# Will this change to a Trainium2 kernel pass its check?

The kernel runs 3 model parts in a row (ast, sdxl, stablelm) on the 8 cores of one Trainium2 chip. It is written with Tile and Bass and kept as a source tree under src/, which a build step joins into one file. The check builds it, runs it in the instruction-level simulator with the race detector on, and compares the outputs with a reference. The source before the change passes.

## The change

~~~diff
--- a/src/ast/layer.py
+++ b/src/ast/layer.py
@@ -24,7 +24,7 @@
     for i in range(LAYERS):
         x = p.x_in if i == 0 else p.x
         if i == 0:
-            qkv(k, p, i, x, lambda: (warm(), p.early.turn(k.arena.banks[0])), first_steps)
+            qkv(k, p, i, x, lambda: (warm(5), p.early.turn(k.arena.banks[0])), first_steps)
         else:
             qkv(k, p, i, x, warm, lambda: memory.turn(k, sdxl))
         v_bias = lambda u, i=i: p.cols.by_layer("b_v", i, u)[:HEAD]
--- /dev/null
+++ b/src/common/versions.py
@@ -0,0 +1,32 @@
+def versions(k, cond, more, less):
+    nc, ex = k.nc, k.exchange
+    slots = k.arena.banks
+    engines = ((k.pe, nc.tensor), (k.act, nc.scalar), (k.dve, nc.vector), (k.pool, nc.gpsimd))
+    def tallies():
+        return [t for t, _ in engines] + k.stream.sems + [*k.loads.values(), *ex.arrivals.values(), *ex.departures.values()]
+    before = {t: (t.at, dict(t.seen)) for t in tallies()}
+    due, credits = dict(ex.due), [list(s.credits) for s in slots]
+    with nc.If(cond):
+        more()
+    after, left = {t: (t.at, t.seen) for t in tallies()}, [s.credits for s in slots]
+    for t in tallies():
+        t.at, t.seen = before.get(t, (0, {}))
+        t.seen = dict(t.seen)
+    ex.due = due
+    for slot, c in zip(slots, credits):
+        slot.credits = c
+    with nc.Else():
+        less()
+        for t, eng in engines:
+            missing = after[t][0] - t.at
+            assert missing >= 0
+            if missing:
+                t.wait(eng, t.at)
+                eng.sem_inc(t.sem, missing)
+                t.at += missing
+    for t in tallies():
+        assert t.at == after[t][0], t.sem
+        t.seen = {e: min(m, after[t][1].get(e, 0)) for e, m in t.seen.items()}
+    for slot, c in zip(slots, left):
+        slot.credits = c
+
--- a/src/schedule.py
+++ b/src/schedule.py
@@ -4,9 +4,10 @@
 from src.common.chip import rank_of
 from src.common.consts import identity
 from src.common.core import Core
-from src.common.dims import ACTF, BF16, TOKENS
+from src.common.dims import ACTF, BF16, DIE, TOKENS
 from src.common.norm import NormBuffers
 from src.common.section import hand_over, section
+from src.common.versions import versions
 from src.sdxl import layer as sdxl
 from src.sdxl import memory
 from src.sdxl import plan as sdxl_plan
@@ -33,12 +34,13 @@
         a.cols.load(nc.scalar)
         nc.scalar.preload_act_table(ACTF.Exp)
         q.load_table(k)
+        second = nc.partition_id([nc.tensor.engine, nc.vector.engine, nc.gpsimd.engine, nc.scalar.engine]) >= DIE
         k.start_warm()
         identity(k)
         k.norm.start(k)
         memory.constants(k, s)
-        def warm():
-            k.warm(8, k.arena.banks[2])
+        def warm(n=8):
+            k.warm(n, k.arena.banks[2])
         def more_loads():
             s.cols.load(nc.sync)
             q.cols.load(nc.sync)
@@ -53,7 +55,8 @@
     store(tc, outs[1][:, :], y1_all[:TOKENS, :])
     store(tc, outs[0][:, :], y0_all[:TOKENS, :])
     with section(k, "lm", apart=q.rows):
-        lm.attend(k, q)
+        k.exchange.drain()
+        versions(k, second, lambda: lm.attend(k, q, True), lambda: lm.attend(k, q, False))
         for t, _, _ in rows_out:
             hand_over(k, q.rows[t], f"lm_y{t}", ranks=(0,), eng=nc.gpsimd if t == 1 else nc.scalar)
         k.exchange.drain()
--- a/src/stablelm/attention.py
+++ b/src/stablelm/attention.py
@@ -3,18 +3,20 @@
 from src.stablelm.heads import unite
 from src.stablelm.output import add_pair, share_mix
 CHUNKS = ((0, 0), (LOCAL, PART), (288, 0), (480, 0))
-def score(k, p, h, t):
+def score(k, p, h, t, far):
     nc, bank = k.nc, k.arena.banks[(0, 1, 5)[(2 * h + t) % 3]]
     k.act.wait(nc.tensor, p.turned["q", h])
     bank.claim(nc.tensor)
     q, near = p.Q[:, h, t * PART : (t + 1) * PART], (t + 1) * PART
     nc.tensor.matmul(bank.ap[:PART, :near], lhsT=q, rhs=p.K[:, h, :near], start=True, stop=False)
-    nc.tensor.matmul(bank.ap[:PART, near - PART : near], lhsT=k.ident[:, :PART], rhs=p.masks[:, 0, :PART], start=False, stop=True)
-    tally, mark = p.got["lm_K"]
-    tally.wait(nc.tensor, mark)
-    ins = nc.tensor.matmul(bank.ap[:PART, near : near + LOCAL], lhsT=q, rhs=p.K_far[:, h, :], start=True, stop=True)
+    ins = nc.tensor.matmul(bank.ap[:PART, near - PART : near], lhsT=k.ident[:, :PART], rhs=p.masks[:, 0, :PART], start=False, stop=True)
+    if far:
+        tally, mark = p.got["lm_K"]
+        tally.wait(nc.tensor, mark)
+        ins = nc.tensor.matmul(bank.ap[:PART, near : near + LOCAL], lhsT=q, rhs=p.K_far[:, h, :], start=True, stop=True)
     k.pe.wait(nc.vector, k.pe.tick(ins))
-    k.dve.tick(nc.vector.tensor_reduce(p.nmb[:PART, h, t : t + 1], bank.ap[:PART, : near + LOCAL], axis=AXIS.X, op=ALU.max, negate=True))
+    src = bank.ap[:PART, : near + LOCAL * far]
+    k.dve.tick(nc.vector.tensor_reduce(p.nmb[:PART, h, t : t + 1], src, axis=AXIS.X, op=ALU.max, negate=True))
     bank.give(k.dve)
     p.maxima[h] = k.dve.at
 def row(k, p, h):
@@ -28,7 +30,7 @@
     k.pe.wait(nc.scalar, k.pe.tick(ins))
     p.rows_done[h] = k.act.tick(nc.scalar.copy(p.Q[HEAD : HEAD + 1, h, :], out[:, :LOCAL]))
     bank.give(k.act)
-def probs(k, p, h):
+def probs(k, p, h, has_far):
     nc, pt = k.nc, p.PT[h % 2]
     k.act.wait(nc.tensor, p.rows_done[h])
     q, ident, mask = p.Q[:, h, :], k.ident[:, :PART], p.masks[:, 1, :PART]
@@ -42,25 +44,27 @@
     k.pe.wait(nc.scalar, k.pe.tick(ins))
     pt.claim(nc.scalar)
     n = LOCAL + PART
-    k.act.tick(nc.scalar.activation(pt.ap[:PART, :n], near.ap[:PART, :n], ACTF.Exp, scale=SCALE))
+    p.probs_done[h] = k.act.tick(nc.scalar.activation(pt.ap[:PART, :n], near.ap[:PART, :n], ACTF.Exp, scale=SCALE))
     near.give(k.act)
+    if not has_far:
+        return
     far.claim(nc.tensor)
     for c in range(2):
         ins = nc.tensor.matmul(far.ap[:PART, c * LOCAL : (c + 1) * LOCAL], lhsT=p.K_far[:, h, c * PART : (c + 1) * PART], rhs=q, start=True, stop=True)
     k.pe.wait(nc.scalar, k.pe.tick(ins))
     p.probs_done[h] = k.act.tick(nc.scalar.activation(pt.ap[:PART, n : n + 2 * LOCAL], far.ap[:PART, : 2 * LOCAL], ACTF.Exp, scale=SCALE))
     far.give(k.act)
-def values(k, p, h):
+def values(k, p, h, far):
     nc, width = k.nc, HEAD + 1
     k.act.wait(nc.tensor, p.probs_done[h])
     bank, pt = k.arena.banks[6], p.PT[h % 2]
     bank.claim(nc.tensor)
-    if h == 0:
+    if h == 0 and far:
         tally, mark = p.got["lm_V"]
         tally.wait(nc.tensor, mark)
     for t in range(2):
         out = bank.ap[:PART, (2 * (h % 2) + t) * width : (2 * (h % 2) + t + 1) * width]
-        chunks = [n for n in range(4) if n != 1 or t == 1]
+        chunks = [n for n in range(4 if far else 2) if n != 1 or t == 1]
         for n in chunks:
             col = CHUNKS[n][0] + t * PART - CHUNKS[n][1]
             v = (p.V, p.V_far)[n // 2][:, n % 2, h, :width]
@@ -100,14 +104,14 @@
         k.act.tick(nc.scalar.activation(dst, out[:, :LOCAL], ACTF.Identity, bias=bias))
         bank.give(k.act)
     share_mix(k, p, b)
-def attention(k, p):
+def attention(k, p, far):
     nc = k.nc
     p.maxima, p.rows_done, p.probs_done, p.divided = {}, {}, {}, {}
     k.pool.wait(nc.tensor, k.pool.at)
     steps = [(h, t) for h in range(HEADS) for t in range(2)]
     def scores(n=1, warm=0):
         for step in steps[:n]:
-            score(k, p, *step)
+            score(k, p, *step, far)
             k.warm(warm, k.arena.banks[6])
         del steps[:n]
     scores(3, warm=1)
@@ -115,21 +119,21 @@
     scores(3)
     for h in range(HEADS):
         if h == 0:
-            probs(k, p, 0)
+            probs(k, p, 0, far)
             row(k, p, 1)
             unite(k, p, *p.lag)
         elif h + 1 < HEADS:
             row(k, p, h + 1)
         if h > 0:
-            probs(k, p, h)
+            probs(k, p, h, far)
         scores()
         if h > 0:
-            values(k, p, h - 1)
+            values(k, p, h - 1, far)
         scores()
         if h > 2 and h % 2 == 1:
             turn(k, p, h // 2 - 1)
     k.warm(2, k.arena.banks[0])
-    values(k, p, HEADS - 1)
+    values(k, p, HEADS - 1, far)
     add_pair(k, p, 0, 0)
     turn(k, p, PAIRS - 1)
     for g in (1, 2):
--- a/src/stablelm/layer.py
+++ b/src/stablelm/layer.py
@@ -59,7 +59,7 @@
         k.pool.tick(k.nc.gpsimd.memset(pt.ap[PART:P], 0.0))
     qkv(k, p)
     k.warm(3, k.arena.banks[5])
-def attend(k, p):
-    attention(k, p)
+def attend(k, p, far):
+    attention(k, p, far)
     output.project(k, p)
 
~~~

## Review

Nothing has been printed yet beyond the diff, which branches the lm attention on partition_id and edits tally marks in src/common/versions.py. Which files does src/ hold, so that the tallies, exchange and stream can be found?

~~~text
$ wc -l src/*
     1 src/NAME
    23 src/ast/attention.py
    11 src/ast/config.py
    47 src/ast/layer.py
    83 src/ast/mlp.py
    90 src/ast/plan.py
   206 src/build.py
   110 src/common/arena.py
   284 src/common/attend.py
    14 src/common/chip.py
    68 src/common/consts.py
    39 src/common/core.py
    16 src/common/dims.py
    79 src/common/exchange.py
    61 src/common/heads.py
   112 src/common/mlp.py
    87 src/common/norm.py
   115 src/common/qkv.py
    59 src/common/residual.py
    26 src/common/section.py
   102 src/common/stream.py
    26 src/common/tally.py
    36 src/main.py
    69 src/schedule.py
    12 src/sdxl/config.py
   148 src/sdxl/cross_attention.py
    24 src/sdxl/layer.py
    88 src/sdxl/memory.py
   100 src/sdxl/mlp.py
    71 src/sdxl/plan.py
    37 src/sdxl/self_attention.py
   136 src/stablelm/attention.py
    16 src/stablelm/config.py
    98 src/stablelm/heads.py
    42 src/stablelm/inputs.py
    64 src/stablelm/layer.py
    68 src/stablelm/output.py
   109 src/stablelm/plan.py
    49 src/stablelm/weights.py
  2826 total
~~~

The listing showed 39 files, with src/common/tally.py at 26 lines. What do the tally fields at and seen, which the new versions function rewrites, and the wait method do?

~~~text
$ cat -n src/common/tally.py | sed -n '1,26p'
1	class Tally:
2	    def __init__(self, tc, name):
3	        self.sem = tc.alloc_semaphore(name)
4	        self.at = 0
5	        self.seen = {}
6	    def tick(self, ins, by=1):
7	        ins.then_inc(self.sem, by)
8	        self.at += by
9	        return self.at
10	    def expect(self, by):
11	        self.at += by
12	        return self.at
13	    def wait(self, eng, mark):
14	        if mark > self.seen.get(eng.engine, 0):
15	            eng.wait_ge(self.sem, mark)
16	            self.seen[eng.engine] = mark
17	class Slot:
18	    def __init__(self, ap):
19	        self.ap = ap
20	        self.credits = []
21	    def claim(self, eng):
22	        for tally, mark in self.credits:
23	            tally.wait(eng, mark)
24	        self.credits = []
25	    def give(self, tally, mark=None):
26	        self.credits.append((tally, tally.at if mark is None else mark))
~~~

The listing showed src/common/exchange.py at 79 lines. What do due, arrivals and departures hold there, which the new versions function saves and restores, and what does drain do?

~~~text
$ cat -n src/common/exchange.py | sed -n '1,79p'
1	from concourse import bass
2	from src.common.chip import ARMS, ENGINES, FAR, NEAR, place_of, rank_of
3	from src.common.dims import CORES, DIE
4	from src.common.tally import Tally
5	PORTS = 32
6	class Exchange:
7	    def __init__(self, k):
8	        self.k, self.nc = k, k.nc
9	        self.arrivals, self.departures = {}, {}
10	        self.due = {}
11	    def arrived(self, name):
12	        if name not in self.arrivals:
13	            self.arrivals[name] = Tally(self.k.tc, f"arrived_{name}")
14	        return self.arrivals[name]
15	    def sent(self, name):
16	        if name not in self.departures:
17	            self.departures[name] = Tally(self.k.tc, f"sent_{name}")
18	        return self.departures[name]
19	    def left(self, name):
20	        return self.sent(name), self.sent(name).at
21	    def send(self, name, plan, distances=range(CORES), ends=None):
22	        ends = ends or (lambda d: name)
23	        near, far = [d for d in distances if d < DIE], [d for d in distances if d >= DIE]
24	        if far:
25	            groups = ((NEAR, near), (FAR, far))
26	        elif len(near) > 1:
27	            groups = ((NEAR, near[0::2]), (FAR, near[1::2]))
28	        else:
29	            groups = ((NEAR, near), (FAR, near))
30	        for d in distances:
31	            self.arrived(ends(d))
32	            self.due[ends(d)] = self.due.get(ends(d), 0) + ENGINES * sum(d in group for _, group in groups)
33	        counts, idle = set(), []
34	        for arm in self.nc.gpsimd.switch_core_id(n=ARMS):
35	            me = rank_of(arm)
36	            transfers = []
37	            for mask, group in groups:
38	                pieces = []
39	                for d in group:
40	                    moves = plan(me, me ^ d)
41	                    end = dict(write_sem=self.arrived(ends(d)).sem, **place_of(arm, me ^ d))
42	                    moves = [m for src, dst in moves for m in cut(src, dst)]
43	                    if near == [d]:
44	                        moves = split(moves)[groups.index((mask, group))]
45	                    elif mask == FAR:
46	                        moves = moves[len(moves) // 2 :] + moves[: len(moves) // 2]
47	                    pieces += [([src], [bass.Dst(dst, **end)]) for src, dst in moves]
48	                if pieces:
49	                    transfers.append(bass.RemoteDMATransfer(dma_engine_mask=mask, pieces=pieces))
50	            if transfers:
51	                self.nc.gpsimd.remote_dma_fused(transfers, local_sem=self.sent(name).sem)
52	                counts.add(ENGINES * len(transfers))
53	            else:
54	                idle.append(rank_of(arm))
55	        assert len(counts) == 1, (name, counts)
56	        if idle:
57	            for arm in self.nc.gpsimd.switch_core_id(n=ARMS):
58	                if rank_of(arm) in idle:
59	                    self.nc.gpsimd.sem_inc(self.sent(name).sem, max(counts))
60	        self.sent(name).expect(counts.pop())
61	    def got(self, name):
62	        return self.arrived(name), self.arrived(name).expect(self.due.pop(name))
63	    def drain(self, *names):
64	        for name, tally in self.departures.items():
65	            if not names or name in names:
66	                tally.wait(self.nc.gpsimd, tally.at)
67	def split(moves):
68	    pairs = len(moves) // 2 * 2
69	    out = [moves[0:pairs:2], moves[1:pairs:2]]
70	    for src, dst in moves[pairs:]:
71	        half = src.shape[0] // 2
72	        out[0].append((src[:half], dst[:half]))
73	        out[1].append((src[half:], dst[half:]))
74	    return out
75	def cut(src, dst):
76	    side = dst if "SB" in str(dst.space) else src
77	    first, n = side.start_partition(), side.shape[0]
78	    edges = [0] + [e for e in range(1, n) if (first + e) % PORTS == 0] + [n]
79	    return [(src[a:z], dst[a:z]) for a, z in zip(edges, edges[1:])]
~~~

The listing showed src/stablelm/attention.py at 136 lines. Which waits and ticks does the old lm attention issue on each engine, before the change splits it by the far flag?

~~~text
$ cat -n src/stablelm/attention.py | sed -n '1,80p'
1	from src.common.dims import ACTF, ALU, AXIS, BF16, HEAD, SCALE
2	from src.stablelm.config import HEADS, LOCAL, PAIRS, PART
3	from src.stablelm.heads import unite
4	from src.stablelm.output import add_pair, share_mix
5	CHUNKS = ((0, 0), (LOCAL, PART), (288, 0), (480, 0))
6	def score(k, p, h, t):
7	    nc, bank = k.nc, k.arena.banks[(0, 1, 5)[(2 * h + t) % 3]]
8	    k.act.wait(nc.tensor, p.turned["q", h])
9	    bank.claim(nc.tensor)
10	    q, near = p.Q[:, h, t * PART : (t + 1) * PART], (t + 1) * PART
11	    nc.tensor.matmul(bank.ap[:PART, :near], lhsT=q, rhs=p.K[:, h, :near], start=True, stop=False)
12	    nc.tensor.matmul(bank.ap[:PART, near - PART : near], lhsT=k.ident[:, :PART], rhs=p.masks[:, 0, :PART], start=False, stop=True)
13	    tally, mark = p.got["lm_K"]
14	    tally.wait(nc.tensor, mark)
15	    ins = nc.tensor.matmul(bank.ap[:PART, near : near + LOCAL], lhsT=q, rhs=p.K_far[:, h, :], start=True, stop=True)
16	    k.pe.wait(nc.vector, k.pe.tick(ins))
17	    k.dve.tick(nc.vector.tensor_reduce(p.nmb[:PART, h, t : t + 1], bank.ap[:PART, : near + LOCAL], axis=AXIS.X, op=ALU.max, negate=True))
18	    bank.give(k.dve)
19	    p.maxima[h] = k.dve.at
20	def row(k, p, h):
21	    nc = k.nc
22	    bank = k.arena.banks[7]
23	    k.dve.wait(nc.tensor, p.maxima[h])
24	    bank.claim(nc.tensor)
25	    out = bank.ap[HEAD : HEAD + 1]
26	    for t in range(2):
27	        ins = nc.tensor.matmul(out[:, t * PART : (t + 1) * PART], lhsT=p.nmb[:PART, h, t : t + 1], rhs=k.ident[:PART, :PART], start=True, stop=True)
28	    k.pe.wait(nc.scalar, k.pe.tick(ins))
29	    p.rows_done[h] = k.act.tick(nc.scalar.copy(p.Q[HEAD : HEAD + 1, h, :], out[:, :LOCAL]))
30	    bank.give(k.act)
31	def probs(k, p, h):
32	    nc, pt = k.nc, p.PT[h % 2]
33	    k.act.wait(nc.tensor, p.rows_done[h])
34	    q, ident, mask = p.Q[:, h, :], k.ident[:, :PART], p.masks[:, 1, :PART]
35	    near, far = k.arena.banks[2 + h % 2], k.arena.banks[4]
36	    near.claim(nc.tensor)
37	    nc.tensor.matmul(near.ap[:PART, :LOCAL], lhsT=p.K[:, h, :PART], rhs=q, start=True, stop=False)
38	    nc.tensor.matmul(near.ap[:PART, :PART], lhsT=ident, rhs=mask, start=False, stop=True)
39	    last = near.ap[:PART, LOCAL : LOCAL + PART]
40	    nc.tensor.matmul(last, lhsT=p.K[:, h, PART:], rhs=q[:, PART:], start=True, stop=False)
41	    ins = nc.tensor.matmul(last, lhsT=ident, rhs=mask, start=False, stop=True)
42	    k.pe.wait(nc.scalar, k.pe.tick(ins))
43	    pt.claim(nc.scalar)
44	    n = LOCAL + PART
45	    k.act.tick(nc.scalar.activation(pt.ap[:PART, :n], near.ap[:PART, :n], ACTF.Exp, scale=SCALE))
46	    near.give(k.act)
47	    far.claim(nc.tensor)
48	    for c in range(2):
49	        ins = nc.tensor.matmul(far.ap[:PART, c * LOCAL : (c + 1) * LOCAL], lhsT=p.K_far[:, h, c * PART : (c + 1) * PART], rhs=q, start=True, stop=True)
50	    k.pe.wait(nc.scalar, k.pe.tick(ins))
51	    p.probs_done[h] = k.act.tick(nc.scalar.activation(pt.ap[:PART, n : n + 2 * LOCAL], far.ap[:PART, : 2 * LOCAL], ACTF.Exp, scale=SCALE))
52	    far.give(k.act)
53	def values(k, p, h):
54	    nc, width = k.nc, HEAD + 1
55	    k.act.wait(nc.tensor, p.probs_done[h])
56	    bank, pt = k.arena.banks[6], p.PT[h % 2]
57	    bank.claim(nc.tensor)
58	    if h == 0:
59	        tally, mark = p.got["lm_V"]
60	        tally.wait(nc.tensor, mark)
61	    for t in range(2):
62	        out = bank.ap[:PART, (2 * (h % 2) + t) * width : (2 * (h % 2) + t + 1) * width]
63	        chunks = [n for n in range(4) if n != 1 or t == 1]
64	        for n in chunks:
65	            col = CHUNKS[n][0] + t * PART - CHUNKS[n][1]
66	            v = (p.V, p.V_far)[n // 2][:, n % 2, h, :width]
67	            ins = nc.tensor.matmul(out, lhsT=pt.ap[:, col : col + PART], rhs=v, start=n == 0, stop=n == chunks[-1])
68	    m = k.pe.tick(ins)
69	    pt.give(k.pe)
70	    if h % 2 == 0:
71	        return
72	    k.pe.wait(nc.vector, m)
73	    b = h // 2
74	    src = bank.ap[:PART, : 4 * width].rearrange("t (h q e) -> t h q e", h=2, q=2)
75	    rec = p.recs[:PART, b % 2, :].rearrange("t (h q) -> t h q", h=2)
76	    k.dve.wait(nc.vector, k.dve.tick(nc.vector.reciprocal(rec, src[:, :, :, HEAD])))
77	    for side in range(2):
78	        wide = rec[:, side, :].unsqueeze(2).to_broadcast([PART, 2, HEAD])
79	        k.dve.tick(nc.vector.tensor_tensor(p.mix[:PART, :, 2 * b + side, :], src[:, side, :, :HEAD], wide, op=ALU.mult))
80	    bank.give(k.dve)
~~~

Lines 32, 43 and 69 of src/stablelm/attention.py show PT slots that are claimed on the scalar engine and given to k.pe; the new function saves credits of k.arena.banks. Do lines 81 to 136 claim more objects of this kind, and what clears them?

~~~text
$ cat -n src/stablelm/attention.py | sed -n '80,136p'
80	    bank.give(k.dve)
81	    p.divided[b] = k.dve.at
82	def turn(k, p, b):
83	    nc, last = k.nc, b == PAIRS - 1
84	    k.dve.wait(nc.tensor, p.divided[b])
85	    bank = k.arena.banks[6]
86	    bank.claim(nc.tensor)
87	    out = bank.ap.bitcast(BF16)[:, 2 * 4 * (HEAD + 1) :]
88	    for t in range(2):
89	        src = p.mix[:PART, t, 2 * b : 2 * b + 2, :].rearrange("t h e -> t (h e)")
90	        ins = nc.tensor.transpose(out[:, t * PART : (t + 1) * PART], src, k.ident[:PART, :PART])
91	    m = k.pe.tick(ins)
92	    n = 2 * PAIRS + b
93	    bias, dst = p.bias[:, n : n + 1], p.mixT[:, b, :]
94	    if last:
95	        k.pe.wait(nc.vector, m)
96	        k.dve.tick(nc.vector.tensor_scalar(dst, out[:, :LOCAL], bias, None, ALU.add))
97	        bank.give(k.dve)
98	    else:
99	        k.pe.wait(nc.scalar, m)
100	        k.act.tick(nc.scalar.activation(dst, out[:, :LOCAL], ACTF.Identity, bias=bias))
101	        bank.give(k.act)
102	    share_mix(k, p, b)
103	def attention(k, p):
104	    nc = k.nc
105	    p.maxima, p.rows_done, p.probs_done, p.divided = {}, {}, {}, {}
106	    k.pool.wait(nc.tensor, k.pool.at)
107	    steps = [(h, t) for h in range(HEADS) for t in range(2)]
108	    def scores(n=1, warm=0):
109	        for step in steps[:n]:
110	            score(k, p, *step)
111	            k.warm(warm, k.arena.banks[6])
112	        del steps[:n]
113	    scores(3, warm=1)
114	    row(k, p, 0)
115	    scores(3)
116	    for h in range(HEADS):
117	        if h == 0:
118	            probs(k, p, 0)
119	            row(k, p, 1)
120	            unite(k, p, *p.lag)
121	        elif h + 1 < HEADS:
122	            row(k, p, h + 1)
123	        if h > 0:
124	            probs(k, p, h)
125	        scores()
126	        if h > 0:
127	            values(k, p, h - 1)
128	        scores()
129	        if h > 2 and h % 2 == 1:
130	            turn(k, p, h // 2 - 1)
131	    k.warm(2, k.arena.banks[0])
132	    values(k, p, HEADS - 1)
133	    add_pair(k, p, 0, 0)
134	    turn(k, p, PAIRS - 1)
135	    for g in (1, 2):
136	        add_pair(k, p, 0, g)
~~~

A Slot clears its credits at claim and gains them at give. Where in src/ are Slot objects made, and where are their credits touched?

~~~text
$ grep -rnE 'Slot\(|credits|\bPT\b|\.PT\[' src
src/sdxl/plan.py:36:        self.Q, self.K, self.V, self.PT, self.mixn, self.mix_in = ast.Q, ast.K, ast.V, ast.PT, ast.mixn, ast.mix_in
src/sdxl/plan.py:54:        self.acts = [Slot(a.shared(f"act{i}", [P, UNIT], BF16)[:]) for i in range(2)]
src/common/arena.py:94:        self.banks = [Slot(self.psum[:, i, :]) for i in range(8)]
src/common/tally.py:20:        self.credits = []
src/common/tally.py:22:        for tally, mark in self.credits:
src/common/tally.py:24:        self.credits = []
src/common/tally.py:26:        self.credits.append((tally, tally.at if mark is None else mark))
src/common/attend.py:34:        self.Q, self.K, self.V, self.mixT, self.PT, self.mixn = p.Q, p.K, p.V, p.mixT, p.PT, p.mixn
src/common/attend.py:37:        self.turn_bank = Slot(self.r_bank.ap[:HEAD])
src/common/attend.py:38:        self.turn_bank.credits = list(self.r_bank.credits)
src/common/attend.py:111:        self.r_bank.credits += self.turn_bank.credits
src/common/attend.py:174:        self.PT[u % 2].claim(nc.scalar)
src/common/attend.py:182:        self.exp((u, c), ins, bank, bank.ap[:, :UNIT], self.PT[u % 2].ap[:, c, :])
src/common/attend.py:190:        self.exp((u, tb, half), ins, bank, src, self.PT[u % 2].ap[:, 3 * half : 3 * half + 3, tb * P : (tb + 1) * P])
src/common/attend.py:197:        lhsT, v = self.PT[u % 2].ap[:, c, tb * P : (tb + 1) * P], self.V[:, c // 3, u, c % 3, : HEAD + 1]
src/common/attend.py:223:                self.PT[u % 2].give(k.pe)
src/common/attend.py:227:        self.PT[u % 2].give(self.k.pe)
src/ast/plan.py:71:        self.mixn = [Slot(a.shared(f"mixn{i}", [P, 3, HEAD], BF16)[:]) for i in range(2)]
src/ast/plan.py:72:        self.PT = [Slot(a.shared(f"PT{i}", [P, 6, UNIT], BF16)[:]) for i in range(2)]
src/stablelm/layer.py:58:    for pt in p.PT:
src/stablelm/plan.py:45:        self.PT = [Slot(a.shared(f"lm_PT{i}", [P, 7 * PART], BF16)[:]) for i in range(2)]
src/stablelm/attention.py:32:    nc, pt = k.nc, p.PT[h % 2]
src/stablelm/attention.py:56:    bank, pt = k.arena.banks[6], p.PT[h % 2]
~~~

PT0 and PT1 of the lm stage are Slots made at line 45 of src/stablelm/plan.py, apart from k.arena.banks (line 94 of src/common/arena.py), so versions leaves their credits alone; the hazards to weigh are stale PT credits, marks of one branch used by the other, sends under a branch, and unwritten far bytes. What does output.py issue and mutate in attend?

~~~text
$ cat -n src/stablelm/output.py | sed -n '1,68p'
1	from src.common.dims import ALU, DIE, P
2	from src.stablelm.config import OUT, OWN_COLS, PAIRS, ROWS
3	from src.stablelm.weights import chunk
4	def share_mix(k, p, b):
5	    for tally in (k.dve, k.act):
6	        tally.wait(k.nc.gpsimd, tally.at)
7	    k.exchange.send(f"lm_mix{b}", lambda me, to: [(p.mixT[:, b, :], p.mix_all[:, me % DIE, b, :])], distances=range(DIE))
8	    p.got["lm_mix", b] = k.exchange.got(f"lm_mix{b}")
9	def groups(k):
10	    half, (first, n) = OWN_COLS // 2, ROWS[1]
11	    halves = [slice(0, half), slice(half, OWN_COLS)]
12	    rest = [(slice(j * n, (j + 1) * n), first, n, cols) for j, cols in enumerate(halves)]
13	    banks = [k.arena.banks[i] for i in (0, 1, 5)]
14	    return list(zip(banks, [[(slice(0, P), 0, P, cols)] for cols in halves] + [rest]))
15	def add_pair(k, p, b, g):
16	    nc, (bank, parts) = k.nc, groups(k)[g]
17	    if b == 0:
18	        bank.claim(nc.tensor)
19	    tally, mark = p.got["lm_mix", b]
20	    tally.wait(nc.tensor, mark)
21	    if (b, g) == (0, 2):
22	        tally, mark = p.got["lm_x"]
23	        tally.wait(nc.tensor, mark)
24	        for tile, _, n, cols in parts:
25	            nc.tensor.matmul(bank.ap[tile, : OWN_COLS // 2], lhsT=k.ident[:n, :n], rhs=p.xres[:n, 1, cols], start=True, stop=False)
26	    for i in range(DIE):
27	        for tile, first, n, cols in parts:
28	            lhsT, w = p.mix_all[:, i, b, first : first + n], chunk(k, "o", PAIRS * i + b)[:, cols]
29	            start, stop = (b, i) == (0, 0) and g < 2, (b, i) == (PAIRS - 1, DIE - 1)
30	            ins = nc.tensor.matmul(bank.ap[tile, : OWN_COLS // 2], lhsT=lhsT, rhs=w, start=start, stop=stop)
31	    return k.pe.tick(ins)
32	def project(k, p):
33	    nc, half = k.nc, OWN_COLS // 2
34	    tally, mark = p.got["lm_x"]
35	    tally.wait(nc.vector, mark)
36	    for b in range(1, PAIRS - 1):
37	        for g in range(3):
38	            add_pair(k, p, b, g)
39	    (first, second, (bank, tiles)) = groups(k)
40	    for j, (rows_bank, _) in enumerate((first, second)):
41	        cols = slice(j * half, (j + 1) * half)
42	        k.pe.wait(nc.vector, add_pair(k, p, PAIRS - 1, j))
43	        m = k.dve.tick(nc.vector.tensor_tensor(p.y[:, 0, cols], rows_bank.ap[:, :half], p.xres[:, 0, cols], op=ALU.add))
44	        rows_bank.give(k.dve)
45	        k.dve.wait(nc.gpsimd, m)
46	        send_rows(k, p, 2 + j, [p.y[:, 0, cols]], (DIE, 2 * DIE))
47	    send_rows(k, p, 0, [p.y[:, 0, :]], (0, DIE))
48	    m = add_pair(k, p, PAIRS - 1, 2)
49	    for (tile, *_), (eng, tally) in zip(tiles, ((nc.vector, k.dve), (nc.scalar, k.act))):
50	        k.pe.wait(eng, m)
51	        dst, src = p.y[tile, 1, :half], bank.ap[tile, :half]
52	        tally.wait(nc.gpsimd, tally.tick(nc.vector.tensor_copy(dst, src) if eng is nc.vector else nc.scalar.copy(dst, src)))
53	        bank.give(tally)
54	    send_rows(k, p, 1, [p.y[tile, 1, :half] for tile, *_ in tiles], (0, DIE))
55	def send_rows(k, p, rows, parts, dies):
56	    cols = parts[0].shape[-1]
57	    def plan(me, to):
58	        if to or not dies[0] <= me < dies[1]:
59	            return []
60	        first = cols * len(parts) * (me % DIE)
61	        return [(src, p.rows[rows][:, first + cols * j : first + cols * (j + 1)]) for j, src in enumerate(parts)]
62	    k.exchange.send(f"lm_y{rows}", plan, distances=range(*dies))
63	    k.exchange.got(f"lm_y{rows}")
64	def stores(p, out):
65	    far = out[OUT[2][0] :, :].rearrange("n (i j c) -> n i j c", i=DIE, j=2)
66	    near = [(t, p.rows[t][:, :], out[first : first + n, :]) for t, (first, n, _) in enumerate(OUT[:2])]
67	    halves = [(t, p.rows[t][:, :].rearrange("n (i c) -> n i c", i=DIE), far[:, :, t - 2, :]) for t in (2, 3)]
68	    return [near[0], halves[0], near[1], halves[1]]
~~~

unite, imported from src/stablelm/heads.py, runs in both branches with p.lag. Which marks and slots does heads.py touch, and are they restored between the branches?

~~~text
$ cat -n src/stablelm/heads.py | sed -n '1,80p'
1	from src.common.chip import ARMS, rank_of
2	from src.common.dims import ALU, BF16, DIE, HEAD, P
3	from src.common.exchange import ENGINES
4	from src.stablelm.config import LOCAL, PAIRS, PART, XN_CHUNKS
5	from src.stablelm.weights import NAMES, scaled
6	def bias_of(p, name, b):
7	    n = PAIRS * NAMES.index(name) + b
8	    return p.bias[:, n : n + 1]
9	def project(k, p, name, bank, b):
10	    nc = k.nc
11	    bank.claim(nc.tensor)
12	    for tally, mark in p.scaled[name]:
13	        tally.wait(nc.tensor, mark)
14	    out = bank.ap[:, :LOCAL].rearrange("p (r n) -> p r n", r=DIE)
15	    for c in range(XN_CHUNKS):
16	        w = scaled(k, p, name, c)
17	        ins = nc.tensor.matmul(out, lhsT=w[:, b * P : (b + 1) * P], rhs=p.hT_all[:, :, c, :], start=c == 0, stop=c == XN_CHUNKS - 1)
18	    m = k.pe.tick(ins)
19	    if b == PAIRS - 1:
20	        for i in range(2):
21	            k.stream.release(f"lm_{name}{i}", m)
22	    return m
23	def qkv(k, p):
24	    nc, banks = k.nc, k.arena.banks
25	    k.dve.wait(nc.vector, p.bias_mark)
26	    for tally, mark in (p.h_own, p.got["lm_h"]):
27	        tally.wait(nc.tensor, mark)
28	    lag = None
29	    for b in range(PAIRS):
30	        turned = spin(k, p, "k", b, banks[b % 2])
31	        if lag:
32	            unite(k, p, *lag)
33	        lag = turned
34	    for b in range(PAIRS):
35	        bank = banks[4 + b % 2]
36	        k.pe.wait(nc.scalar, project(k, p, "v", bank, b))
37	        k.act.tick(nc.scalar.copy(p.vT[:, b, :], bank.ap[:, :LOCAL]))
38	        bank.give(k.act)
39	        if lag:
40	            unite(k, p, *lag)
41	            lag = None
42	            far(k, p, "lm_K", p.K[0:HEAD], p.K_far[0:HEAD])
43	    v_mark = k.act.at
44	    for b in range(PAIRS):
45	        turned = spin(k, p, "q", b, banks[b % 2])
46	        if b == 0:
47	            turn_values(k, p, v_mark)
48	            far(k, p, "lm_V", p.V[:PART], p.V_far[:PART])
49	        if lag:
50	            unite(k, p, *lag)
51	        lag = turned
52	    p.lag = lag
53	def spin(k, p, name, b, bank):
54	    V, n = k.nc.vector, len(p.united)
55	    m = project(k, p, name, bank, b)
56	    k.pe.wait(V, m)
57	    if n > 1:
58	        k.pe.wait(V, p.united[n - 2])
59	    for out, factor in zip(p.turns[n % 2], (p.cos, p.sin)):
60	        k.dve.tick(V.scalar_tensor_tensor(out[:], bank.ap[:, :LOCAL], bias_of(p, name, b), factor[:], ALU.add, ALU.mult))
61	    bank.give(k.dve)
62	    p.united.append(0)
63	    return name, b, n, k.dve.at
64	def unite(k, p, name, b, n, ready):
65	    nc, bank, (with_cos, with_sin) = k.nc, k.arena.banks[2 + n % 2], p.turns[n % 2]
66	    k.dve.wait(nc.tensor, ready)
67	    bank.claim(nc.tensor)
68	    nc.tensor.matmul(bank.ap[:, :LOCAL], lhsT=k.ident[:], rhs=with_cos[:], start=True, stop=False)
69	    p.united[n] = k.pe.tick(nc.tensor.matmul(bank.ap[:, :LOCAL], lhsT=p.tables[:, :P], rhs=with_sin[:], start=False, stop=True))
70	    k.pe.wait(nc.scalar, k.pe.at)
71	    out = p.K if name == "k" else p.Q
72	    for side in range(2):
73	        rows = slice(side * HEAD, (side + 1) * HEAD)
74	        p.turned[name, 2 * b + side] = k.act.tick(nc.scalar.copy(out[:HEAD, 2 * b + side, :], bank.ap[rows, :LOCAL]))
75	    bank.give(k.act)
76	def turn_values(k, p, mark):
77	    nc, banks = k.nc, k.arena.banks
78	    k.act.wait(nc.tensor, mark)
79	    for c, (eng, tally) in enumerate(((nc.vector, k.dve), (nc.scalar, k.act))):
80	        bank = banks[6 + c]
~~~

heads.py lines 64 to 75 showed unite writes p.united and p.turned, marks that both branches set; heads.py and output.py showed no Slot besides banks and PT claimed in attend. versions names k.pe, k.act, k.dve, k.pool, k.loads and k.stream.sems. What does src/common/core.py define for these, and what does k.warm issue?

~~~text
$ cat -n src/common/core.py | sed -n '1,39p'
1	from src.common.arena import Arena
2	from src.common.dims import BF16, P
3	from src.common.exchange import Exchange
4	from src.common.stream import Stream
5	from src.common.tally import Tally
6	class Core:
7	    def __init__(self, tc, ins, outs):
8	        self.tc, self.nc, self.ins, self.outs = tc, tc.nc, ins, outs
9	        self.pe = Tally(tc, "pe_done")
10	        self.act = Tally(tc, "act_done")
11	        self.dve = Tally(tc, "dve_done")
12	        self.pool = Tally(tc, "pool_done")
13	        self.loads = {}
14	        self.arena = Arena(tc.nc)
15	        self.ident = self.arena.kept("ident", [P, P], BF16)
16	        self.idle = self.arena.kept("idle", [P, 512], BF16)
17	        self.token = self.arena.kept("token", [32, 4], BF16)
18	        self.stream = Stream(self)
19	        self.exchange = Exchange(self)
20	    def start_warm(self):
21	        self.dve.tick(self.nc.vector.memset(self.idle[:], 0.0))
22	        self.idle_mark = self.dve.at
23	    def warm(self, n, bank, cols=512):
24	        nc = self.nc
25	        if not n:
26	            return
27	        self.dve.wait(nc.tensor, self.idle_mark)
28	        bank.claim(nc.tensor)
29	        for _ in range(n):
30	            nc.tensor.matmul(bank.ap[:, :cols], lhsT=self.idle[:, :P], rhs=self.idle[:, :cols], start=True, stop=True)
31	    def side(self, name, out, in_, queue=None):
32	        if name not in self.loads:
33	            self.loads[name] = Tally(self.tc, f"load_{name}")
34	        self.loads[name].tick((queue or self.nc.sync).dma_start(out=out, in_=in_), 16)
35	    def loaded(self, name, *engines):
36	        tally = self.loads[name]
37	        for eng in engines:
38	            tally.wait(eng, tally.at)
39	        return tally, tally.at
~~~

core.py showed that k.warm ticks no tally and that each of k.pe, k.act, k.dve and k.pool is one semaphore. How many heads and pairs does the lm stage have, so that PE ticks up to the last give of PT0 can be counted?

~~~text
$ cat -n src/stablelm/config.py | sed -n '1,16p'
1	WIDTH = 2048
2	CHUNKS = 16
3	XN_CHUNKS = 10
4	POSITIONS = 320
5	OWN = 48
6	LOCAL = 192
7	PART = 96
8	OWN_COLS = 512
9	HEADS = 8
10	PAIRS = HEADS // 2
11	ROTARY = 8
12	EPS = 1e-6
13	ROWS = ((0, 128), (128, 64))
14	OUT = ((0, 128, WIDTH), (128, 64, WIDTH), (192, 128, WIDTH // 2), (192, 128, WIDTH // 2))
15	Y_WIDTH = 1280
16	NEVER = -(2.0**100)
~~~

HEADS is 8. src/stablelm/layer.py line 58 loops over p.PT, per the search, and the memsets there tick k.pool. Do lines 1 to 64 leave credits on PT before attend, and how is the far data prepared on cores of the first die?

~~~text
$ cat -n src/stablelm/layer.py | sed -n '1,64p'
1	from src.common.chip import ARMS, rank_of
2	from src.common.dims import DIE, HEAD, P
3	from src.stablelm import output
4	from src.stablelm.attention import attention
5	from src.stablelm.config import CHUNKS, NEVER, PART, XN_CHUNKS
6	from src.stablelm.heads import qkv
7	from src.stablelm.inputs import residual, share
8	from src.stablelm.plan import nc_pool
9	from src.stablelm.weights import HALF, add_biases, biases, fold, steps, times
10	def clear(k, p):
11	    nc, pool = k.nc, nc_pool(k)
12	    k.pe.wait(nc.gpsimd, k.pe.at)
13	    for t in (p.Q, p.K, p.K_far):
14	        pool(lambda: nc.gpsimd.memset(t[HEAD:P], 0.0))
15	    for t in (p.K, p.K_far):
16	        pool(lambda: nc.gpsimd.memset(t[HEAD : HEAD + 1], 1.0))
17	    pool(lambda: nc.gpsimd.memset(p.Q[PART : PART + 1], 1.0))
18	    pool(lambda: nc.gpsimd.memset(p.V[:], 1.0))
19	    pool(lambda: nc.gpsimd.memset(p.V_far[PART:P], 0.0))
20	    k.pool.wait(nc.gpsimd, k.pool.at)
21	    for arm in nc.gpsimd.switch_core_id(n=ARMS):
22	        if rank_of(arm) < DIE:
23	            for n, (t, value) in enumerate(((p.K_far[PART : PART + 1], NEVER), (p.K_far[0:HEAD], 0.0), (p.V_far[:PART], 0.0))):
24	                nc.gpsimd.wait_ge(k.pool.sem, k.pool.at + n)
25	                nc.gpsimd.memset(t, value).then_inc(k.pool.sem, 1)
26	        else:
27	            nc.gpsimd.sem_inc(k.pool.sem, 3)
28	    k.pool.expect(3)
29	def in_mlp(k, p):
30	    def done(name):
31	        p.scaled[name] = [(k.dve, k.dve.at)]
32	    p.scaled = {}
33	    v, w = ([*steps(k, p, name), lambda name=name: done(name)] for name in ("v", "k"))
34	    return v[:HALF], v[HALF:] + w
35	def early_biases(k, p):
36	    biases(k, p, "q", k.arena.banks[5])
37	def norm(k, p):
38	    nc, ex = k.nc, k.exchange
39	    p.united, p.turned = [], {}
40	    ex.drain()
41	    nc.gpsimd.sem_inc(k.pool.sem, 1)
42	    drained = k.pool.expect(1)
43	    bank = k.arena.banks[5]
44	    share(k, p, lambda: (biases(k, p, "v", bank), k.warm(4, k.arena.banks[2])))
45	    for eng in (nc.scalar, nc.vector):
46	        k.pool.wait(eng, drained)
47	    residual(k, p)
48	    biases(k, p, "k", bank)
49	    for c in range(XN_CHUNKS):
50	        times(k, p, "q", c, on_act=c < 8)
51	    for c in range(CHUNKS - XN_CHUNKS):
52	        fold(k, p, "q", c)
53	    p.scaled["q"] = [(k.dve, k.dve.at), (k.act, k.act.at)]
54	    add_biases(k, p, bank)
55	    k.warm(4, k.arena.banks[2])
56	def project(k, p):
57	    k.stream.window(17, k.exchange.left("lm_h"))
58	    for pt in p.PT:
59	        k.pool.tick(k.nc.gpsimd.memset(pt.ap[PART:P], 0.0))
60	    qkv(k, p)
61	    k.warm(3, k.arena.banks[5])
62	def attend(k, p):
63	    attention(k, p)
64	    output.project(k, p)
~~~

layer.py lines 58 and 59 memset PT without give, so PT holds no credit before attend. The numbering of partition_id in this simulator was not shown. Does the run stop at the PT claim of the Else branch?

## Verdict

1. The change traces attend twice: more() with far chunks under If, less() without them under Else. Before, it was traced once, and PT held no credit on entry (layer.py 58-59 only memsets).
2. versions restores tallies, ex.due and credits of k.arena.banks. PT0 and PT1 are Slots of plan.py line 45, outside banks (arena.py line 94), so their credits survive from more().
3. In more(), values(6) gives PT0 last. With base B, its PE mark is B+50: 16 scores, 8 rows, 1 unite, 16 probs, 7 values, 2 turns.
4. In less(), probs(0) reaches pt.claim (attention.py 43): the scalar engine waits for pe_done at B+50, as seen was restored. PE stops at the latest in values(0), line 55, waiting for probs_done[0], which that scalar engine must tick. PE ticks before it: 7 scores and rows at the start, probs 1, row 1, unite 1, two scores, row 1, probs 1, score 1, so B+15. The padding sem_inc stands behind less(). This weighs most and fires.
5. Due counts, arrivals and departures are restored and resent alike. united and turned are rewritten before the heads that need them. Far PT columns are not read with two chunks.
6. Open: the numbering of partition_id, and build limits on nested switches; likely harmless.

Forecast: deadlock.

## The check

~~~text
tile_stack_ast_sdxl_stablelm.py: 38 modules, 2697 lines
E   concourse.bass_interp.DeadlockException: Deadlock detected!
Core 4 deadlocked waiting for Sem97 (barrier_Pool_Activation_PE_DVE_SP_release), sem=0 is_ge 1 in I-35526:  PE EventSemaphore wait:S[barrier_Pool_Activation_PE_DVE_SP_release]>=1  update:S[barrier_Pool_Activation_PE_DVE_SP_release]--1
Core 4 deadlocked waiting for Sem97 (barrier_Pool_Activation_PE_DVE_SP_release), sem=0 is_ge 1 in I-35524: ACT EventSemaphore wait:S[barrier_Pool_Activation_PE_DVE_SP_release]>=1  update:S[barrier_Pool_Activation_PE_DVE_SP_release]--1
Core 4 deadlocked waiting for Sem97 (barrier_Pool_Activation_PE_DVE_SP_release), sem=0 is_ge 1 in I-35528: DVE EventSemaphore wait:S[barrier_Pool_Activation_PE_DVE_SP_release]>=1  update:S[barrier_Pool_Activation_PE_DVE_SP_release]--1
Core 4 deadlocked waiting for Sem97 (barrier_Pool_Activation_PE_DVE_SP_release), sem=0 is_ge 1 in I-35530:  SP EventSemaphore wait:S[barrier_Pool_Activation_PE_DVE_SP_release]>=1  update:S[barrier_Pool_Activation_PE_DVE_SP_release]--1
(cores stuck: [0, 1, 2, 3, 4, 5, 6, 7]; every core's waits and its program are in check.log)
1 failed
~~~

## Finding the cause

The run deadlocked, and the printed excerpt shows core 4 at a barrier with all 8 cores stuck, but not what cores 0 to 3 wait for. Which waits does check.log list for Core 0 and the compute tallies?

~~~text
$ grep -rnE 'Core [0-3] deadlocked|_done\b.*is_ge' check.log
14493: I-3745:  [WORKER 1] Core 0 deadlocked
14494: Core 0 deadlocked waiting for Sem103 (dve_done), sem=377 is_ge 386 in instruction I-24602
14495: Core 0 deadlocked waiting for Sem101 (pe_done), sem=469 is_ge 507 in instruction I-24505
14496: Core 0 deadlocked waiting for Sem102 (act_done), sem=294 is_ge 296 in instruction I-24525
14497: Core 0 deadlocked waiting for Sem101 (pe_done), sem=469 is_ge 472 in instruction I-24538
14498: Core 0 deadlocked waiting for Sem194 (handed_lm_y0), sem=0 is_ge 1 in instruction I-28001
14545: I-35574:  PL RemoteDMAHostgenRebase isa_opcode=145 instr=[145, 16, 0, 0, 0, 0, 0, 0, 0, 0, 0, 0, 0, 0, 0, 0, 0, 0, 0, 0, 0, 0, 0, 0, 0, 0, 0, 0, 0, 0, 0, 0, 0, 0, 0, 0, 0, 0, [WORKER 4] Core 3 deadlocked
14546: Core 3 deadlocked waiting for Sem177 (done_lm), sem=0 is_ge 1 in instruction I-35559
14547: Core 3 deadlocked waiting for Sem103 (dve_done), sem=377 is_ge 386 in instruction I-24602
14548: Core 3 deadlocked waiting for Sem101 (pe_done), sem=469 is_ge 507 in instruction I-24505
14549: Core 3 deadlocked waiting for Sem102 (act_done), sem=294 is_ge 296 in instruction I-24525
14550: Core 3 deadlocked waiting for Sem101 (pe_done), sem=469 is_ge 472 in instruction I-24538
14727: I-419:  PL RemoteDMAHostgenTr [WORKER 2] Core 1 deadlocked
14728: Core 1 deadlocked waiting for Sem177 (done_lm), sem=0 is_ge 1 in instruction I-35559
14729: Core 1 deadlocked waiting for Sem103 (dve_done), sem=377 is_ge 386 in instruction I-24602
14730: Core 1 deadlocked waiting for Sem101 (pe_done), sem=469 is_ge 507 in instruction I-24505
14731: Core 1 deadlocked waiting for Sem102 (act_done), sem=294 is_ge 296 in instruction I-24525
14732: Core 1 deadlocked waiting for Sem101 (pe_done), sem=469 is_ge 472 in instruction I-24538
18697: I-723:  PL RemoteDMAHostgenTriggerAnt out=[dt.bfloat16@timed_kernel/ast_hT_106_set+1152:[[2304, 32], [1, 576]], dt.bfloat16@timed_kernel/ast_hT_106_set+148608:[[2304, 32], [1, 576]], dt.bfloat16@timed_kernel/ast_hT_106_set+74880:[[2304, 32], [1, 576]], dt.bfloat16@timed_kernel/ast_hT_106_set+222336:[[2304, 32], 
18698: Core 2 deadlocked waiting for Sem177 (done_lm), sem=0 is_ge 1 in instruction I-35559
18699: Core 2 deadlocked waiting for Sem103 (dve_done), sem=377 is_ge 386 in instruction I-24602
18700: Core 2 deadlocked waiting for Sem101 (pe_done), sem=469 is_ge 507 in instruction I-24505
18701: Core 2 deadlocked waiting for Sem102 (act_done), sem=294 is_ge 296 in instruction I-24525
18702: Core 2 deadlocked waiting for Sem101 (pe_done), sem=469 is_ge 472 in instruction I-24538
~~~

The excerpt lists a wait for pe_done, 469 against 507, in I-24505 on each of cores 0 to 3, but does not name its engine. How does src/common/versions.py read as it now stands, where the slots to be saved and restored are listed?

~~~text
$ cat -n src/common/versions.py | sed -n '1,32p'
1	def versions(k, cond, more, less):
2	    nc, ex = k.nc, k.exchange
3	    slots = k.arena.banks
4	    engines = ((k.pe, nc.tensor), (k.act, nc.scalar), (k.dve, nc.vector), (k.pool, nc.gpsimd))
5	    def tallies():
6	        return [t for t, _ in engines] + k.stream.sems + [*k.loads.values(), *ex.arrivals.values(), *ex.departures.values()]
7	    before = {t: (t.at, dict(t.seen)) for t in tallies()}
8	    due, credits = dict(ex.due), [list(s.credits) for s in slots]
9	    with nc.If(cond):
10	        more()
11	    after, left = {t: (t.at, t.seen) for t in tallies()}, [s.credits for s in slots]
12	    for t in tallies():
13	        t.at, t.seen = before.get(t, (0, {}))
14	        t.seen = dict(t.seen)
15	    ex.due = due
16	    for slot, c in zip(slots, credits):
17	        slot.credits = c
18	    with nc.Else():
19	        less()
20	        for t, eng in engines:
21	            missing = after[t][0] - t.at
22	            assert missing >= 0
23	            if missing:
24	                t.wait(eng, t.at)
25	                eng.sem_inc(t.sem, missing)
26	                t.at += missing
27	    for t in tallies():
28	        assert t.at == after[t][0], t.sem
29	        t.seen = {e: min(m, after[t][1].get(e, 0)) for e, m in t.seen.items()}
30	    for slot, c in zip(slots, left):
31	        slot.credits = c
~~~

The excerpt does not show the call site of versions. On which line does src/schedule.py call it, and is the name used elsewhere in src/?

~~~text
$ grep -rnE versions src
src/schedule.py:10:from src.common.versions import versions
src/schedule.py:59:        versions(k, second, lambda: lm.attend(k, q, True), lambda: lm.attend(k, q, False))
src/common/versions.py:1:def versions(k, cond, more, less):
~~~

Cores 0 to 3 wait for pe_done at 469 against 507 in I-24505; versions.py line 3 lists banks only, and schedule.py line 59 is its call. Which engine and instruction is I-24505, with I-24525, I-24538 and I-24602?

~~~text
$ grep -rnE '^ ?I-(24505|24506|24525|24538|24602):.{0,200}' check.log
(nothing)
~~~

No line of check.log starts with those four instruction numbers, so the engine of I-24505 is not shown. Does any line of the log show I-24505 in another place, with its engine?

~~~text
$ grep -rnE '.{0,60}I-24(505|538).{0,140}' check.log
14495: Core 0 deadlocked waiting for Sem101 (pe_done), sem=469 is_ge 507 in instruction I-24505
14497: Core 0 deadlocked waiting for Sem101 (pe_done), sem=469 is_ge 472 in instruction I-24538
14548: Core 3 deadlocked waiting for Sem101 (pe_done), sem=469 is_ge 507 in instruction I-24505
14550: Core 3 deadlocked waiting for Sem101 (pe_done), sem=469 is_ge 472 in instruction I-24538
14730: Core 1 deadlocked waiting for Sem101 (pe_done), sem=469 is_ge 507 in instruction I-24505
14732: Core 1 deadlocked waiting for Sem101 (pe_done), sem=469 is_ge 472 in instruction I-24538
18700: Core 2 deadlocked waiting for Sem101 (pe_done), sem=469 is_ge 507 in instruction I-24505
18702: Core 2 deadlocked waiting for Sem101 (pe_done), sem=469 is_ge 472 in instruction I-24538
~~~

The log shows I-24505 by number alone, so its engine is likely the scalar one. The counts agree: 507 - 50 gives a base of 457, and 469 is 457 + 12, the ticks before row(2). Does saving the credits of q.PT with those of the banks free cores 0 to 3?

Cores 0 to 3 wait for pe_done at 507 with the semaphore at 469. The far branch, traced first, leaves (pe, base + 50) as the credit of PT0 (pt.give in values(6)); 507 - 50 puts the base at 457. versions.py line 3 lists only k.arena.banks, so this credit survives into the Else branch, where pt.claim in probs(0) likely makes the scalar engine wait for it (I-24505). PE runs 12 ticks (7, probs 1, row 1, unite 1, scores 2) to 469, then row(2) claims bank 7, which needs the act tick of row(1): 296 against 294, since probs(0) has not ticked 295. That tick stands behind the blocked wait, so the cycle closes. Line 3 of versions.py, in the change, set it off.

~~~diff
--- a/src/common/versions.py
+++ b/src/common/versions.py
@@ -1,6 +1,6 @@
-def versions(k, cond, more, less):
+def versions(k, cond, more, less, slots=()):
     nc, ex = k.nc, k.exchange
-    slots = k.arena.banks
+    slots = [*k.arena.banks, *slots]
     engines = ((k.pe, nc.tensor), (k.act, nc.scalar), (k.dve, nc.vector), (k.pool, nc.gpsimd))
     def tallies():
         return [t for t, _ in engines] + k.stream.sems + [*k.loads.values(), *ex.arrivals.values(), *ex.departures.values()]
--- a/src/schedule.py
+++ b/src/schedule.py
@@ -56,7 +56,7 @@
     store(tc, outs[0][:, :], y0_all[:TOKENS, :])
     with section(k, "lm", apart=q.rows):
         k.exchange.drain()
-        versions(k, second, lambda: lm.attend(k, q, True), lambda: lm.attend(k, q, False))
+        versions(k, second, lambda: lm.attend(k, q, True), lambda: lm.attend(k, q, False), q.PT)
         for t, _, _ in rows_out:
             hand_over(k, q.rows[t], f"lm_y{t}", ranks=(0,), eng=nc.gpsimd if t == 1 else nc.scalar)
         k.exchange.drain()
~~~

The Else branch starts with empty PT credits, so probs(0) on cores 0 to 3 no longer waits for marks of the far branch. Both branches end at equal tallies, and the check likely passes with the first die skipping the far chunks.

~~~text
tile_stack_ast_sdxl_stablelm.py: 38 modules, 2697 lines
Relative error of output 0 in the simulator: 3.936e-03
Relative error of output 1 in the simulator: 4.770e-03
Relative error of output 2 in the simulator: 5.050e-03
1 passed
~~~

The fix was run again with one part left out at a time (lines of the changed kernel):
- src/common/versions.py:1: needed; without it: E   TypeError: common_versions__versions() takes 4 positional arguments but 5 were given
- src/common/versions.py:3: needed; without it: E   concourse.bass_interp.DeadlockException: Deadlock detected!
- src/schedule.py:59: needed; without it: E   concourse.bass_interp.DeadlockException: Deadlock detected!

## Why

Between its two traces of attend, src/common/versions.py restored the tallies and the credits of k.arena.banks, but not those of the PT Slots made in src/stablelm/plan.py. The far trace left a pe_done mark on PT0; probs(0) in the Else trace claimed PT0 on the scalar engine, and PE needed act ticks queued behind that wait. Cores 0 to 3 waited for pe_done 507 at 469 and act_done 296 at 294. The printed lines do not name the engine of I-24505, but the counts fit. With q.PT among the saved slots the check passed; without the change to line 3 of versions.py or the argument in src/schedule.py it deadlocked again.

In these runs, attend deadlocked when the Else trace began with PT credits left by the other trace, and passed when each trace began with PT free of such credits.

Read before the verdict: src/common/tally.py:1-26, src/common/exchange.py:1-79, src/stablelm/attention.py:1-80, src/stablelm/attention.py:80-136, src/stablelm/output.py:1-68, src/stablelm/heads.py:1-80, src/common/core.py:1-39, src/stablelm/config.py:1-16, src/stablelm/layer.py:1-64.
